# Will this change to a Trainium2 kernel pass its check?

The kernel runs 3 model parts in a row (jina, sd15, granite350) on the 8 cores of one Trainium2 chip. It is written with Tile and Bass and kept as a source tree under src/, which a build step joins into one file. The check builds it, runs it in the instruction-level simulator with the race detector on, and compares the outputs with a reference. The source before the change passes.

## The change

~~~diff
--- a/src/common/consts.py
+++ b/src/common/consts.py
@@ -9,27 +9,27 @@
     c = SimpleNamespace()
     c.eye, c.ones = r.place("eye", [128, 128]), r.place("ones", [128, 128])
     c.ramp = r.place("ramp", [128, 128], F32)
-    c.sign = r.place("sign", [128, 1], F32)
-    c.sign_row, c.own_row = r.place("sign_row", [1, 1], F32), r.place("own_row", [1, 4])
+    c.shift = r.place("shift", [128, 2], F32)
+    c.shift_row, c.own_row = r.place("shift_row", [1, 2], F32), r.place("own_row", [1, 5])
     c.eps = {e: r.place(f"eps{e}", [128, 1], F32) for e in (1e-05, 1e-06)}
     c.raw = [r.place(f"vec_raw{i}", [128, 128]) for i in range(2)]
     c.vec = [r.place(f"vec{i}", [128, 128], F32) for i in range(2)]
     return c
 def load_own(k):
     c = k.const
-    sign = k.nc.inline_tensor(np.array([[1.0], [-1.0]], np.float32), name="sign_table")
+    shift = k.nc.inline_tensor(np.array([[0.0, 1.0], [-1.0, 0.0]], np.float32), name="parity_table")
     k.stream.load("load_own", [
-        (c.sign_row, c.sign_row[:], sign[bass.ds(k.parity, 1), :]), (c.own_row, c.own_row[:, 0:3], k.ins["jina_slope"][:].unsqueeze(0)),
+        (c.shift_row, c.shift_row[:], shift[bass.ds(k.parity, 1), :]), (c.own_row, c.own_row[:, 0:3], k.ins["jina_slope"][:].unsqueeze(0)),
     ])
 def spread_own(k, bank):
     c, slope = k.const, k.jina.slope
-    with Section(k, "own", c.sign_row, c.own_row, c.ones, c.sign, slope, bank) as s:
-        d = s.dve(k.dve.tensor_copy(out=c.own_row[:, 3:4], in_=c.sign_row[:]))
+    with Section(k, "own", c.shift_row, c.own_row, c.ones, c.shift, slope, bank) as s:
+        d = s.dve(k.dve.tensor_copy(out=c.own_row[:, 3:5], in_=c.shift_row[:]))
         k.pe.wait_ge(s.DVE, d)
-        n = s.pe(k.pe.matmul(bank[:, 0:4], lhsT=c.ones[0:1, :], rhs=c.own_row[:], start=True, stop=True))
+        n = s.pe(k.pe.matmul(bank[:, 0:5], lhsT=c.ones[0:1, :], rhs=c.own_row[:], start=True, stop=True))
         k.dve.wait_ge(s.PE, n)
         s.dve(k.dve.tensor_scalar(out=slope[:], in0=bank[:, 0:3], scalar1=-1.0, scalar2=None, op0=ALU.mult))
-        s.dve(k.dve.tensor_copy(out=c.sign[:], in_=bank[:, 3:4]))
+        s.dve(k.dve.tensor_copy(out=c.shift[:], in_=bank[:, 3:5]))
 def make(k):
     c = k.const
     with Section(k, "consts", *c.eps.values()) as s:
--- a/src/jina/attend.py
+++ b/src/jina/attend.py
@@ -4,12 +4,12 @@
 from src.common.section import Section
 ACT, ALU = mybir.ActivationFunctionType, mybir.AluOpType
 def gaps(k):
-    t = k.jina
-    with Section(k, "j_gaps", t.gap, k.const.sign) as s:
+    t, shift = k.jina, k.const.shift
+    with Section(k, "j_gaps", t.gap, shift) as s:
         n = s.pool(k.pool.iota(t.gap[:], [[0, 2], [2, 640]], base=-512, channel_multiplier=-2, allow_small_or_imprecise_dtypes=True))
         k.act.wait_ge(s.POOL, n)
-        s.act(k.act.activation(out=t.gap[:, 0, :], in_=t.gap[:, 0, :], func=ACT.Abs))
-        s.act(k.act.activation(out=t.gap[:, 1, :], in_=t.gap[:, 1, :], func=ACT.Abs, bias=k.const.sign[:]))
+        for i in range(2):
+            s.act(k.act.activation(out=t.gap[:, i, :], in_=t.gap[:, i, :], func=ACT.Abs, bias=shift[:, i : i + 1]))
 def biases(k):
     t = k.jina
     with Section(k, "j_bias", t.gap, t.slope, *t.bias) as s:
--- a/src/jina/load.py
+++ b/src/jina/load.py
@@ -8,9 +8,7 @@
 def positions(k):
     t = k.jina
     x = k.ins["jina_x"][:, :].rearrange("(s p two) f -> two s p f", two=2, p=128)
-    mine, other = (x[bass.ds(at, 1)][0] for at in (k.parity, k.sp.snap(1 - k.parity)))
-    slots = [(t.x[i], t.x[i][:], (mine if i < 3 else other)[i % 3]) for i in range(6)]
-    k.stream.load("j_load_x", slots)
+    k.stream.load("j_load_x", [(t.x[i], t.x[i][:], x[i // 3, i % 3]) for i in range(6)])
 def others(k):
     t = k.jina
     k.stream.load("j_load_wqv", [_weight(k, t.wq, "q"), _weight(k, t.wv, "v")])
--- a/src/jina/qkv.py
+++ b/src/jina/qkv.py
@@ -1,4 +1,4 @@
-from concourse import mybir
+from concourse import bass, mybir
 from src.common import mm, vectors
 from src.common.section import Section
 ACT, ALU = mybir.ActivationFunctionType, mybir.AluOpType
@@ -9,10 +9,10 @@
 def keys(k):
     t = k.jina
     with Section(k, "j_keys", t.x_t, t.wk, k.ps.P0) as s:
-        s.pe(_features(k, k.ps.P0, t.wk, 0, 128, 768))
+        s.pe(_keys(k, k.ps.P0, 0, 128))
 def project(k):
     t, ps = k.jina, k.ps
-    used = (t.x_t, t.wq, t.wk, t.wv, t.k_ab, t.k_c, t.q_ab, t.q_c, t.v, k.const.vec[0], ps.P0, ps.P1, ps.b4, ps.b5, ps.b6, ps.b7)
+    used = (t.x_t, t.wq, t.wk, t.k_ab, t.k_c, t.q_ab, t.q_c, k.const.vec[0], ps.P0, ps.P1, ps.b4, ps.b5)
     with Section(k, "j_qkv", *used) as s:
         _project(k, s)
 def _turn(k, s):
@@ -31,32 +31,37 @@
         else:
             k.dve.wait_ge(s.PE, n)
             free.append((s.DVE, s.dve(k.dve.tensor_copy(out=dst, in_=src))))
-def _features(k, ps, w, lo, hi, n):
+def _keys(k, ps, lo, hi):
     t = k.jina
-    for a in range(0, n, 512):
-        b = min(n, a + 512)
-        last = mm.acc(k, ps[0 : hi - lo, a:b], ((w[:, f, lo:hi], t.x_t[:, f, a:b]) for f in range(6)))
+    for a, b in ((0, 512), (512, 768)):
+        last = mm.acc(k, ps[0 : hi - lo, a:b], ((t.wk[:, f, lo:hi], t.x_t[:, f, a:b]) for f in range(6)))
     return last
+def _queries(k, ps, lo, hi):
+    t = k.jina
+    mine = bass.ds(k.pe_parity * 384, 384)
+    return mm.acc(k, ps[0 : hi - lo, 0:384], ((t.wq[:, f, lo:hi], t.x_t[:, f, mine]) for f in range(6)))
 def _project(k, s):
     t, ps = k.jina, k.ps
     col = lambda name, i, rows: vectors.column(k, name, i, rows)
     s.dve(k.dve.tensor_scalar(out=t.k_ab[:], in0=ps.P0[:, 0:768], scalar1=col("jina_b_k", 0, 128), scalar2=None, op0=ALU.add))
-    n = s.pe(_features(k, ps.b4, t.wq, 0, 128, 384))
+    n = s.pe(_queries(k, ps.b4, 0, 128))
     k.dve.wait_ge(s.PE, n)
-    q = s.dve(k.dve.tensor_scalar(out=t.q_ab[:], in0=ps.b4[:, 0:384], scalar1=col("jina_b_q", 0, 128), scalar2=0.125, op0=ALU.add, op1=ALU.mult))
-    n = s.pe(_features(k, ps.P1, t.wk, 128, 192, 768))
+    s.dve(k.dve.tensor_scalar(out=t.q_ab[:], in0=ps.b4[:, 0:384], scalar1=col("jina_b_q", 0, 128), scalar2=0.125, op0=ALU.add, op1=ALU.mult))
+    n = s.pe(_keys(k, ps.P1, 128, 192))
     k.act.wait_ge(s.PE, n)
     s.act(k.act.activation(out=t.k_c[:], in_=ps.P1[0:64, 0:768], func=ACT.Identity, bias=col("jina_b_k", 1, 64)))
-    n = s.pe(_features(k, ps.b5, t.wq, 128, 192, 384))
+    n = s.pe(_queries(k, ps.b5, 128, 192))
     k.dve.wait_ge(s.PE, n)
     s.dve(k.dve.tensor_scalar(out=t.q_c[:], in0=ps.b5[0:64, 0:384], scalar1=col("jina_b_q", 1, 64), scalar2=0.125, op0=ALU.add, op1=ALU.mult))
-    for i, bank in enumerate((ps.b6, ps.b7, ps.b4)):
-        if bank is ps.b4:
-            k.pe.wait_ge(s.DVE, q)
-        for j in range(2):
-            block = slice(128 * (2 * i + j), 128 * (2 * i + j) + 128)
-            last = mm.acc(k, bank[:, 192 * j : 192 * j + 192], ((t.x_t[:, f, block], t.wv[:, f, :]) for f in range(6)))
-        n = s.pe(last)
-        k.act.wait_ge(s.PE, n)
-        s.act(k.act.copy(out=t.v[:, 2 * i : 2 * i + 2, :].rearrange("p a c -> p (a c)"), in_=bank[:, 0:384]))
+def values(k):
+    t, ps = k.jina, k.ps
+    banks = (ps.b6, ps.b7, ps.b5)
+    with Section(k, "j_values", t.x_t, t.wv, t.v, *banks) as s:
+        for i, bank in enumerate(banks):
+            for j in range(2):
+                block = slice(128 * (2 * i + j), 128 * (2 * i + j) + 128)
+                last = mm.acc(k, bank[:, 192 * j : 192 * j + 192], ((t.x_t[:, f, block], t.wv[:, f, :]) for f in range(6)))
+            n = s.pe(last)
+            k.act.wait_ge(s.PE, n)
+            s.act(k.act.copy(out=t.v[:, 2 * i : 2 * i + 2, :].rearrange("p a c -> p (a c)"), in_=bank[:, 0:384]))
 
--- a/src/schedule.py
+++ b/src/schedule.py
@@ -48,9 +48,10 @@
     k.dve.memset(t.wo_c[64:128], 0.0)
     for p in (t.crit, t.rest):
         k.dve.memset(p.mix[:], 0.0)
+    k.pe_parity = k.pe.snap(k.pe.partition_id() & 1)
+    j_load.positions(k)
     k.pid = k.sp.partition_id()
     k.parity = k.sp.snap(k.pid & 1)
-    j_load.positions(k)
     consts.load_own(k)
     j_load.others(k)
     vectors.load(k, name(jina.VECTORS)[:3], "act")
@@ -88,6 +89,8 @@
             j_attend.scores(k, u[n + 1], pair[(n + 1) % 2])
         if n < 9:
             j_attend.weigh(k, u[n], pair[n % 2])
+        if n == 0:
+            j_qkv.values(k)
         if 1 <= n < 10:
             j_attend.invert(k, u[n - 1])
             j_attend.turn(k, u[n - 1])
@@ -113,14 +116,13 @@
     banks = (ps.b7[:], 0), (ps.P1[:, 0:512], 0), (ps.P1[:, 512:1024], 1)
     ffn.whole(k, j_mixer.net(k, crit), (ps.P1, ps.b6, ps.b7), banks, there)
     s_load.feed(k, there)
-    g_load.past_keys(k, 1, None)
     ffn.table(k, ffn.LOGS)
     exchange.scatter(k, crit.sums[:], crit.all[:])
     s_memory.make(k)
     exchange.gather(k, k.sd15.cross[:], k.sd15.pack[:], "side")
     vectors.make(k, 1, ps.b4)
     j_mixer.total(k, crit)
-    g_load.weights(k, "q", token.drop(k))
+    g_load.past_keys(k, 1, token.drop(k))
     _norm(k, j_mixer.job(k, crit, "m"), lambda: warm(k, ps.P1, 3, 512), lambda: None)
 def _sd15(k):
     t, ps, rest, crit = k.sd15, k.ps, k.jina.rest, k.jina.crit
@@ -134,39 +136,38 @@
     exchange.gather(k, rest.all[:], rest.x1_b[:].rearrange(FLAT), "side")
     s_own.residual(k, crit.y_t)
     s_own.scores(k)
-    g_load.weights(k, "kv", token.drop(k))
+    g_load.weights(k, "q", token.drop(k))
     turn(4)()
     s_own.values(k)
     exchange.scatter(k, sums, every)
     k.drip = ffn.drip(k, j_mixer.net(k, rest))
     ffn.table(k, ffn.TANH)
-    drip(9)()
+    drip(36)()
     ffn.table(k, ffn.LOGS)
     s_cross.total(k)
-    g_load.weights(k, "o", token.drop(k))
+    g_load.weights(k, "kvo", token.drop(k))
     norm.layer(k, s_cross.job(k, "c"))
     s_cross.add_bias(k, "sd15_b_co")
     s_cross.scores(k)
-    ffn.table(k, ffn.TANH)
-    drip(3)()
+    turn(2)()
     s_cross.values(k)
-    ffn.table(k, ffn.LOGS)
     s_cross.project(k)
-    g_keys.rotation(k)
     norm.layer(k, s_cross.job(k, "m"))
+    exchange.gather(k, every, t.h[:].rearrange(FLAT))
     rows_out.turn(k, crit.y_t, crit.y, 6, 32, ps.P0)
-    exchange.gather(k, every, t.h[:].rearrange(FLAT))
     rows_out.send(k, "j_crit", crit.y, 32, 768, k.outs[0][0:256, :])
     ffn.table(k, ffn.TANH)
     s_cross.add_bias(k, "sd15_b_down")
     j_mixer.add_bias(k, rest)
-    drip(12)()
+    drip(18)()
     there = token.new(k)
     ffn.whole(k, s_feed.net(k), (ps.P1, ps.b6, ps.b7), ((ps.b7[:], 0), (ps.P1[:, 0:512], 0), (ps.P1[:, 512:1024], 1)), there)
     g_load.past_values(k, 0, 3, there)
     exchange.scatter(k, sums, every)
-    drip(12)()
-    ffn.table(k, ffn.LOGS)
+    exchange.scatter(k, rest.sums[:], rest.all[:], "side")
+    ffn.table(k, ffn.LOGS)
+    g_keys.rotation(k)
+    _keys(k, 4, (ps.P0, 0), (ps.b4, 0), (ps.b5, 0))
     s_feed.total(k)
     g_load.past_values(k, 3, 4, token.drop(k))
     g_load.weights(k, ("gate", "up", "down"), None)
@@ -174,33 +175,27 @@
     t, ps, rest, crit = k.granite, k.ps, k.jina.rest, k.jina.crit
     every, sums = t.all[:, :, 0:128], t.sums[:, :, 0:128]
     g_project.start(k, k.sd15.y_t)
-    _keys(k, 2, (ps.P0, 0), (ps.b7, 0))
     norm.rms(k, g_project.job(k, "a"))
-    _keys(k, 2, (ps.P0, 0), (ps.b7, 0))
+    rows_out.turn(k, k.sd15.y_t, k.sd15.y, 5, 32, ps.P0)
+    rows_out.send(k, "s", k.sd15.y, 32, 640, k.outs[1][:, :])
     g_project.project(k)
-    _keys(k, 2, (ps.P0, 0), (ps.b7, 0))
-    _drip(k, 3)
     g_attend.scores(k)
-    _drip(k, 6)
+    j_mixer.total(k, rest)
     g_attend.weights(k)
-    _drip(k, 9)
-    exchange.scatter(k, rest.sums[:], rest.all[:], "side")
+    norm.center(k, j_mixer.job(k, rest, "m"))
     g_attend.values(k)
-    rows_out.turn(k, k.sd15.y_t, k.sd15.y, 5, 32, ps.P0)
+    norm.finish(k, j_mixer.job(k, rest, "m"))
     g_feed.out_project(k)
     norm.rms(k, g_project.job(k, "m"))
     exchange.gather(k, every, t.h[:].rearrange(FLAT))
-    rows_out.send(k, "s", k.sd15.y, 32, 640, k.outs[1][:, :])
-    ffn.table(k, ffn.TANH)
-    j_mixer.total(k, rest)
-    norm.center(k, j_mixer.job(k, rest, "m"))
+    ffn.table(k, ffn.TANH)
+    rows_out.turn(k, rest.y_t, rest.y, 6, 64, ps.P0)
+    rows_out.send(k, "j_rest", rest.y, 64, 768, k.outs[0][256:768, :])
+    warm(k, ps.b7, 4)
     ffn.whole(k, g_feed.net(k), (ps.P1, ps.b6, ps.b7), ((ps.b6[:], 0), (ps.b7[:], 0)))
     exchange.scatter(k, sums, every)
-    ffn.table(k, ffn.LOGS)
-    norm.finish(k, j_mixer.job(k, rest, "m"))
-    rows_out.turn(k, rest.y_t, rest.y, 6, 64, ps.P0)
+    warm(k, ps.P0, 5)
     g_feed.total(k)
     rows_out.turn(k, t.y_t, t.y, 8, 16, ps.P1)
     rows_out.send(k, "g", t.y, 16, 1024, k.outs[2][:, :], parity=False, stream=None)
-    rows_out.send(k, "j_rest", rest.y, 64, 768, k.outs[0][256:768, :])
 
~~~

## Review

The diff moves loads, splits the value projection of jina into its own section and reorders the schedule. What does the first part of src/schedule.py set up, and which steps stand around positions and load_own?

~~~text
$ cat -n src/schedule.py | sed -n '1,80p'
1	from src.common import consts, exchange, ffn, norm, rows_out, token, vectors
2	from src.common.ctx import Ctx
3	from src.common.warm import warm
4	from src.granite import attend as g_attend
5	from src.granite import config as granite
6	from src.granite import feed as g_feed
7	from src.granite import keys as g_keys
8	from src.granite import load as g_load
9	from src.granite import plan as g_plan
10	from src.granite import project as g_project
11	from src.jina import attend as j_attend
12	from src.jina import config as jina
13	from src.jina import load as j_load
14	from src.jina import mixer as j_mixer
15	from src.jina import plan as j_plan
16	from src.jina import qkv as j_qkv
17	from src.sd15 import config as sd15
18	from src.sd15 import cross as s_cross
19	from src.sd15 import feed as s_feed
20	from src.sd15 import load as s_load
21	from src.sd15 import memory as s_memory
22	from src.sd15 import own as s_own
23	from src.sd15 import plan as s_plan
24	FLAT = "p m r -> p (m r)"
25	def run(tc, ins, outs):
26	    k = Ctx(tc, ins, outs)
27	    k.const = consts.place(k.arena)
28	    k.jina = j_plan.place(k.arena)
29	    k.sd15 = s_plan.place(k.arena, k.jina)
30	    k.granite = g_plan.place(k.arena, k.jina)
31	    k.vec_rows = vectors.table(jina.VECTORS, sd15.VECTORS + granite.VECTORS)
32	    with tc.manual_schedule():
33	        _begin(k)
34	        _jina(k)
35	        _sd15(k)
36	        _granite(k)
37	def _norm(k, job, gap, rest):
38	    norm.center(k, job)
39	    gap()
40	    norm.finish(k, job)
41	    rest()
42	def _begin(k):
43	    name = lambda layer: [n for n, _ in layer]
44	    t, ps = k.jina, k.ps
45	    j_load.keys(k)
46	    consts.make(k)
47	    k.dve.memset(k.sd15.wcq[:, :, 640:688], 0.0)
48	    k.dve.memset(t.wo_c[64:128], 0.0)
49	    for p in (t.crit, t.rest):
50	        k.dve.memset(p.mix[:], 0.0)
51	    k.pid = k.sp.partition_id()
52	    k.parity = k.sp.snap(k.pid & 1)
53	    j_load.positions(k)
54	    consts.load_own(k)
55	    j_load.others(k)
56	    vectors.load(k, name(jina.VECTORS)[:3], "act")
57	    ffn.table(k, ffn.LOGS)
58	    warm(k, ps.b7, 10)
59	    vectors.load(k, name(jina.VECTORS)[3:], "sp")
60	    j_qkv.turn(k)
61	    j_qkv.keys(k)
62	    consts.spread_own(k, ps.b6)
63	    j_attend.gaps(k)
64	    vectors.make(k, 0, ps.b7)
65	    j_load.own(k)
66	    s_load.memory(k)
67	    s_load.own(k, None)
68	    vectors.load(k, name(sd15.VECTORS + granite.VECTORS), "sp")
69	    g_keys.shift_table(k)
70	    s_load.cross(k, None)
71	    j_qkv.project(k)
72	    j_attend.biases(k)
73	    j_mixer.own_rows(k)
74	    g_load.past_keys(k, 0, None)
75	def _keys(k, n, *banks):
76	    for i in range(n):
77	        k.keys.send(banks[i % len(banks)])
78	def _drip(k, n):
79	    for _ in range(n):
80	        next(k.drip, None)
~~~

Lines 1 to 80 of src/schedule.py gave the begin order before the change. What order do the phases after line 80 of src/schedule.py give to loads, exchanges, drips and outputs before the change?

~~~text
$ cat -n src/schedule.py | sed -n '81,160p'
81	def _attention(k):
82	    crit, rest = k.jina.crit, k.jina.rest
83	    u = j_attend.units(crit, 0) + j_attend.units(rest, 3)
84	    pair = (k.ps.P0, k.ps.P1)
85	    j_attend.scores(k, u[0], pair[0])
86	    for n in range(11):
87	        if n < 8:
88	            j_attend.scores(k, u[n + 1], pair[(n + 1) % 2])
89	        if n < 9:
90	            j_attend.weigh(k, u[n], pair[n % 2])
91	        if 1 <= n < 10:
92	            j_attend.invert(k, u[n - 1])
93	            j_attend.turn(k, u[n - 1])
94	        if n >= 2:
95	            j_attend.mix(k, u[n - 2])
96	        if n == 4:
97	            exchange.scatter(k, crit.mix_in[:], crit.mix[:])
98	def _jina(k):
99	    t, ps = k.jina, k.ps
100	    crit, rest = t.crit, t.rest
101	    k.keys = g_keys.drip(k)
102	    next(k.keys)
103	    _attention(k)
104	    j_mixer.project(k, crit)
105	    _norm(k, j_mixer.job(k, crit, "a"), lambda: warm(k, ps.P1, 3, 512), lambda: warm(k, ps.P1, 2, 512))
106	    exchange.gather(k, crit.all[:], crit.x1_b[:].rearrange(FLAT))
107	    exchange.scatter(k, rest.mix_in[:], rest.mix[:], "side")
108	    ffn.table(k, ffn.TANH)
109	    j_mixer.add_bias(k, crit)
110	    _keys(k, 6, (ps.P0, 0), (ps.b4, 0), (ps.b5, 0))
111	    warm(k, ps.P0, 3)
112	    there = token.new(k)
113	    banks = (ps.b7[:], 0), (ps.P1[:, 0:512], 0), (ps.P1[:, 512:1024], 1)
114	    ffn.whole(k, j_mixer.net(k, crit), (ps.P1, ps.b6, ps.b7), banks, there)
115	    s_load.feed(k, there)
116	    g_load.past_keys(k, 1, None)
117	    ffn.table(k, ffn.LOGS)
118	    exchange.scatter(k, crit.sums[:], crit.all[:])
119	    s_memory.make(k)
120	    exchange.gather(k, k.sd15.cross[:], k.sd15.pack[:], "side")
121	    vectors.make(k, 1, ps.b4)
122	    j_mixer.total(k, crit)
123	    g_load.weights(k, "q", token.drop(k))
124	    _norm(k, j_mixer.job(k, crit, "m"), lambda: warm(k, ps.P1, 3, 512), lambda: None)
125	def _sd15(k):
126	    t, ps, rest, crit = k.sd15, k.ps, k.jina.rest, k.jina.crit
127	    every, sums = t.all[:, :, 0:160], t.sums[:, :, 0:160]
128	    turn = lambda n: lambda: _keys(k, n, (ps.P0, 0), (ps.b4, 0), (ps.b5, 0))
129	    drip = lambda n: lambda: _drip(k, n)
130	    _norm(k, s_own.first_job(k, crit.y_t), lambda: warm(k, ps.P1, 3, 512), lambda: None)
131	    exchange.gather(k, every, t.h[:].rearrange(FLAT))
132	    j_mixer.project(k, rest)
133	    norm.layer(k, j_mixer.job(k, rest, "a"))
134	    exchange.gather(k, rest.all[:], rest.x1_b[:].rearrange(FLAT), "side")
135	    s_own.residual(k, crit.y_t)
136	    s_own.scores(k)
137	    g_load.weights(k, "kv", token.drop(k))
138	    turn(4)()
139	    s_own.values(k)
140	    exchange.scatter(k, sums, every)
141	    k.drip = ffn.drip(k, j_mixer.net(k, rest))
142	    ffn.table(k, ffn.TANH)
143	    drip(9)()
144	    ffn.table(k, ffn.LOGS)
145	    s_cross.total(k)
146	    g_load.weights(k, "o", token.drop(k))
147	    norm.layer(k, s_cross.job(k, "c"))
148	    s_cross.add_bias(k, "sd15_b_co")
149	    s_cross.scores(k)
150	    ffn.table(k, ffn.TANH)
151	    drip(3)()
152	    s_cross.values(k)
153	    ffn.table(k, ffn.LOGS)
154	    s_cross.project(k)
155	    g_keys.rotation(k)
156	    norm.layer(k, s_cross.job(k, "m"))
157	    rows_out.turn(k, crit.y_t, crit.y, 6, 32, ps.P0)
158	    exchange.gather(k, every, t.h[:].rearrange(FLAT))
159	    rows_out.send(k, "j_crit", crit.y, 32, 768, k.outs[0][0:256, :])
160	    ffn.table(k, ffn.TANH)
~~~

The order is printed up to the sd15 tail. Where do the arena blocks come from, and how does src/common/arena.py share bytes between tiles that live at different times?

~~~text
$ cat -n src/common/arena.py | sed -n '1,50p'
1	from types import SimpleNamespace
2	from concourse import mybir
3	F32, BF16 = mybir.dt.float32, mybir.dt.bfloat16
4	SIZE = 212768
5	BANK = 512
6	KB = 1024
7	MAP = {
8	    "const": (0, 6),
9	    "jina_weights": (6, 27),
10	    "granite_feed": (6, 12),
11	    "tokens": (33, 0.25),
12	    "jina_rows": (33.25, 59.75),
13	    "jina_attn": (93, 66),
14	    "sd15_rows": (93, 6.25),
15	    "granite_past": (99.25, 16),
16	    "granite_wq": (119, 16),
17	    "granite_wo": (135, 16),
18	    "granite_wkv": (151, 8),
19	    "sd15_weights": (159, 31),
20	    "granite_values": (159, 16),
21	    "granite_rows": (176, 13),
22	    "granite_rotation": (206, 1.75),
23	    "granite_keys": (190, 16),
24	}
25	class Region:
26	    def __init__(self, arena, start, size):
27	        self.arena, self.start, self.size, self.used = arena, start, size, 0
28	    def place(self, name, shape, dtype=BF16):
29	        nbytes = 4 if dtype == F32 else 2
30	        for n in shape[1:]:
31	            nbytes *= n
32	        at = self.used
33	        self.used = -(-(at + nbytes) // 32) * 32
34	        assert self.used <= self.size, f"{name}: {self.used} bytes, the region has {self.size}"
35	        return self.arena.nc.alloc_sbuf_tensor_at(name, list(shape), dtype, offset=self.arena.base + self.start + at)
36	class Arena:
37	    def __init__(self, nc):
38	        self.nc = nc
39	        self.base = -(-nc.sbuf_base // 32) * 32
40	        nc.alloc_sbuf_tensor("arena", [128, SIZE], mybir.dt.uint8)
41	        self.ps = SimpleNamespace()
42	        for i in range(2):
43	            setattr(self.ps, f"P{i}", nc.alloc_psum_tensor(f"P{i}", [128, 2 * BANK], F32))
44	        for i in range(4, 8):
45	            setattr(self.ps, f"b{i}", nc.alloc_psum_tensor(f"b{i}", [128, BANK], F32))
46	        self.consts, self.tokens = self.region("const"), self.region("tokens")
47	    def region(self, name, skip=0):
48	        start, size = (int(n * KB) for n in MAP[name])
49	        assert start + size <= SIZE, name
50	        return Region(self, start + skip, size - skip)
~~~

The arena lines place tensors at fixed offsets from regions of MAP; jina_attn spans KB 93 to 159, over sd15_rows, granite_past, granite_wq, granite_wo and granite_wkv. Which jina tiles does src/jina/plan.py lay over one another, given that x_t and wv now live until the values section?

~~~text
$ cat -n src/jina/plan.py | sed -n '1,55p'
1	from types import SimpleNamespace
2	from src.common.arena import F32
3	from src.jina.config import CRIT, D, HIDDEN, REST, TILES
4	def place(arena):
5	    t = SimpleNamespace(crit=SimpleNamespace(part=CRIT), rest=SimpleNamespace(part=REST))
6	    _attention(t, arena.region("jina_attn"))
7	    w = arena.region("jina_weights")
8	    t.wo_ab, t.wo_c = (w.place(f"j_wo_{x}", [128, 4, D]) for x in ("ab", "c"))
9	    t.w_gate, t.w_up = (w.place(f"j_w_{x}", [128, TILES, HIDDEN]) for x in ("gate", "up"))
10	    t.w_down = w.place("j_w_down", [128, HIDDEN // 128, D])
11	    r = arena.region("jina_rows")
12	    for p in (t.crit, t.rest):
13	        _rows(p, r)
14	        _feed(p, r)
15	    t.xo = r.place("j_xo", [96, D])
16	    t.xo_t = r.place("j_xo_t", [128, TILES, 96], F32)
17	    t.y_s = r.place("s_y", [32, 640])
18	    return t
19	def _attention(t, r):
20	    t.x = [r.place(f"j_x{i}", [128, D]) for i in range(6)]
21	    t.x_t = r.place("j_x_t", [128, TILES, D])
22	    t.wq, t.wk, t.wv = (r.place(f"j_w{x}", [128, TILES, 192]) for x in "qkv")
23	    at = r.used
24	    t.gap = r.place("j_gap", [128, 2, 640], F32)
25	    after, r.used = r.used, at
26	    third = r.place("j_s2", [128, D], F32), r.place("j_p2", [128, D])
27	    r.used = after
28	    t.slope = r.place("j_slope", [128, 3], F32)
29	    t.bias = [r.place(f"j_bias{c}", [128, 2, 640], F32) for c in range(3)]
30	    t.k_ab, t.k_c = r.place("j_k_ab", [128, D]), r.place("j_k_c", [64, D])
31	    t.q_ab, t.q_c = r.place("j_q_ab", [128, 384]), r.place("j_q_c", [64, 384])
32	    t.v = r.place("j_v", [128, 6, 192])
33	    t.s = [*(r.place(f"j_s{i}", [128, D], F32) for i in range(2)), third[0]]
34	    t.p = [*(r.place(f"j_p{i}", [128, D]) for i in range(2)), third[1]]
35	    t.pt = [r.place(f"j_pt{i}", [128, D]) for i in range(2)]
36	    t.diag = [r.place(f"j_diag{i}", [128, 128]) for i in range(2)]
37	    t.low, t.sum, t.inv = ([r.place(f"j_{x}{i}", [128, 1], F32) for i in range(3)] for x in ("low", "sum", "inv"))
38	def _rows(p, r):
39	    n, rows = p.part.name, p.part.rows
40	    p.mix = r.place(f"j_mix_{n}", [128, 8, rows])
41	    p.mix_in = r.place(f"j_mix_in_{n}", [128, 8, rows])
42	    p.x1 = r.place(f"j_x1_{n}", [128, TILES, rows], F32)
43	    p.x1_b = r.place(f"j_x1_b_{n}", [128, TILES, rows])
44	    p.all = r.place(f"j_all_{n}", [128, 8, TILES * rows])
45	    p.sums = r.place(f"j_sums_{n}", [128, 8, TILES * rows])
46	    p.y_t = r.place(f"j_y_t_{n}", [128, TILES, rows])
47	    p.y = r.place(f"j_y_{n}", [rows, D])
48	    p.z, p.c, p.w = (r.place(f"j_{x}_{n}", [128, TILES, rows], F32) for x in "zcw")
49	    p.z_b, p.q = (r.place(f"j_{x}_{n}", [128, TILES, rows]) for x in ("z_b", "q"))
50	    p.r = r.place(f"j_r_{n}", [128, 2, rows], F32)
51	def _feed(p, r):
52	    n, rows = p.part.name, p.part.count
53	    p.scratch = r.used
54	    p.big = [[r.place(f"j_f{i}{j}_{n}", [128, rows], F32) for i in range(3)] for j in range(2 if rows == 256 else 1)]
55	    p.hid = [r.place(f"j_hid{m}_{n}", [128, rows]) for m in range(3)]
~~~

The keys drip is now emptied inside sd15, with four more sends after rotation. How many sends does src/granite/keys.py offer, and which tiles and tensors does each use?

~~~text
$ cat -n src/granite/keys.py | sed -n '1,36p'
1	import numpy as np
2	from concourse import mybir
3	from src.common import mm, vectors
4	from src.common.section import Section
5	ALU = mybir.AluOpType
6	def drip(k):
7	    t, eye = k.granite, k.const.eye
8	    bank, at = yield
9	    for i in range(16):
10	        past, keys, first = t.past[i // 4], t.keys[i // 4], 4 * (i % 4)
11	        with Section(k, "g_keys", past, keys, eye, bank) as s:
12	            for j in range(4):
13	                last = mm.turn(k, bank[:, at + 128 * j : at + 128 * j + 128], past[:, first + j, :], eye[:])
14	            n = s.pe(last)
15	            dst, src = keys[:, first : first + 4, :].rearrange("p i c -> p (i c)"), bank[:, at : at + 512]
16	            if i % 2:
17	                k.act.wait_ge(s.PE, n)
18	                s.act(k.act.copy(out=dst, in_=src))
19	            else:
20	                k.dve.wait_ge(s.PE, n)
21	                s.dve(k.dve.tensor_copy(out=dst, in_=src))
22	        bank, at = yield
23	def shift_table(k):
24	    shift = np.zeros((128, 128), np.float32)
25	    for e in range(128):
26	        shift[e, e + 32 if e % 64 < 32 else e - 32] = 1.0 if e % 64 < 32 else -1.0
27	    table = k.nc.inline_tensor(shift, name="shift_table")
28	    k.stream.load("g_load_shift", [(k.granite.shift, k.granite.shift[:], table[:, :])])
29	def rotation(k):
30	    t, c = k.granite, k.const
31	    cos, sin = (vectors.column(k, f"granite350_{x}") for x in ("cos", "sin"))
32	    with Section(k, "g_rotation", t.rot, t.shift, t.q2, c.eye, c.vec[1]) as s:
33	        d = s.dve(k.dve.tensor_scalar(out=t.shift[:], in0=t.shift[:], scalar1=sin, scalar2=None, op0=ALU.mult))
34	        k.dve.wait_ge(s.DVE, d)
35	        s.dve(k.dve.scalar_tensor_tensor(out=t.rot[:], in0=c.eye[:], scalar=cos, in1=t.shift[:], op0=ALU.mult, op1=ALU.add))
36	        s.dve(k.dve.memset(t.q2[:], 0.0))
~~~

The keys drip has 16 sends, and 6 plus 4 plus 2 plus 4 in the changed order reach 16; keys.py lines 9 to 13 index 16 pairs per past tile. Where do past, keys and the granite weights lie, and which of them overlay jina tiles?

~~~text
$ cat -n src/granite/plan.py | sed -n '1,34p'
1	from types import SimpleNamespace
2	from src.common.arena import F32
3	from src.granite.config import B, D, HEADS, KV, PAIRS, TILES
4	def place(arena, jina):
5	    t = SimpleNamespace(all=jina.crit.all, sums=jina.crit.sums, big=jina.crit.big, hid=jina.crit.hid)
6	    t.wq = arena.region("granite_wq").place("g_wq", [128, TILES, D])
7	    w = arena.region("granite_wkv")
8	    t.wk, t.wv = (w.place(f"g_w{x}", [128, TILES, 256]) for x in "kv")
9	    f = arena.region("granite_feed")
10	    t.w_gate, t.w_up = (f.place(f"g_w_{x}", [128, TILES, 256]) for x in ("gate", "up"))
11	    t.w_down = f.place("g_w_down", [128, 2, D])
12	    past, keys, values = (arena.region(f"granite_{x}") for x in ("past", "keys", "values"))
13	    cut = lambda r, x: [r.place(f"g_{x}{i}", [128, PAIRS // 4, 128]) for i in range(4)]
14	    t.past = cut(past, "past")
15	    t.keys = cut(keys, "keys")
16	    t.values = cut(values, "values")
17	    t.wo = arena.region("granite_wo").place("g_wo", [128, TILES, D])
18	    r = arena.region("granite_rotation")
19	    t.rot, t.shift = r.place("g_rot", [128, 128]), r.place("g_shift", [128, 128], F32)
20	    t.q2 = r.place("g_q2", [128, 2, B, HEADS])
21	    _rows(t, arena.region("granite_rows"))
22	    return t
23	def _rows(t, r):
24	    t.x, t.w = (r.place(f"g_{x}", [128, TILES, B], F32) for x in "xw")
25	    t.q, t.h, t.mix, t.y_t = (r.place(f"g_{x}", [128, TILES, B]) for x in ("q", "h", "mix", "y_t"))
26	    t.r = r.place("g_r", [128, 2, B], F32)
27	    t.qkv = r.place("g_qkv", [128, 12, B])
28	    t.k_new, t.v_new = (r.place(f"g_{x}_new", [64, B, KV], F32) for x in "kv")
29	    t.prod = r.place("g_prod", [64, B * HEADS])
30	    t.st, t.pt = r.place("g_st", [128, 512]), r.place("g_pt", [128, 2, B, HEADS])
31	    t.diag = [r.place(f"g_diag{i}", [128, 128]) for i in range(2)]
32	    t.low, t.high = r.place("g_low", [128, 2], F32), r.place("g_high", [128, 2])
33	    t.p_new, t.inv, t.add, t.odd = (r.place(f"g_{x}", [64, B * HEADS], F32) for x in ("p_new", "inv", "add", "odd"))
34	    t.y = r.place("g_y", [B, D])
~~~

The jina plan lays attention tiles in KB 93 to 159. Which destinations do the granite loads take?

~~~text
$ cat -n src/granite/load.py | sed -n '1,17p'
1	from src.common.stream import blocks
2	from src.granite.config import PAIRS
3	TILED = "(t p) c -> p t c"
4	STEP = PAIRS // 4
5	def _past(k, name, parts):
6	    src = k.ins[f"granite350_{name}_past"][:, :, :, :].rearrange("b h (p a) e -> p (b h) (a e)", a=2)
7	    return [(part, part[:], src[:, STEP * i : STEP * i + STEP, :]) for i, part in enumerate(parts)]
8	def _weight(k, w, name):
9	    return w, w[:], k.ins[f"granite350_w_{name}"][:, :].rearrange(TILED, p=128)
10	def past_keys(k, half, after):
11	    k.stream.load("g_load_keys", _past(k, "k", k.granite.past)[2 * half : 2 * half + 2], after=after)
12	def past_values(k, first, last, after):
13	    k.stream.load("g_load_values", _past(k, "v", k.granite.values)[first:last], after=after)
14	def weights(k, names, after):
15	    t = k.granite
16	    tensors = {"q": t.wq, "k": t.wk, "v": t.wv, "o": t.wo, "gate": t.w_gate, "up": t.w_up, "down": t.w_down}
17	    k.stream.load("g_load_w", [load for x in names for load in blocks(*_weight(k, tensors[x], x))], after=after)
~~~

The plans answer the layout: past starts at KB 99.25 and x_t follows six x tiles from KB 93, so past_keys at line 74 of src/schedule.py may overwrite x_t before values reads it. A past tile takes 16 by 128 by 2, so 4096 bytes; past0 and past1 span KB 99.25 to 107.25, and x_t KB 102 to 111. The hazards are x_t and past bytes; lost bank waits around rest total and norm; collectives on side; the dynamic PE slice; key drip counts. Which lines of docs/ say how manual_schedule orders accesses to overlapping SBUF tensors and which error a read of replaced bytes gives?

~~~text
$ grep -rnE '(overlap|stale|uninit|released|alias|replaced|last writer|alloc_sbuf_tensor_at)' docs
(library or docs, not printed)
~~~

The part of docs/trainium-docs/programming-models/02-tile.md on tile_critical with done and on manual_schedule is read next.

~~~text
$ cat -n docs/trainium-docs/programming-models/02-tile.md | sed -n '114,190p'
(library or docs, not printed)
~~~

The read Tile page says of sections with done= that tensors count as aliases if alloc_sbuf_tensor_at gave them bytes in common and the name passed for each was different, unless the kernel builds its own SBTensorHandle for one; except among the instructions within one body, Tile orders accesses to aliases as it does overlapping accesses to one tensor, even where their bytes differ. The first past load and values stand in two sections, so the load likely stays ahead of values. No line there names a refusal of stale reads. Does the lib hold a check that an alias's bytes were replaced before a read?

~~~text
$ grep -rnE '(alias.{0,60}(read|stale|refus|overwrit|error|raise)|(reads?|reading) .{0,60}(alias|shared bytes|another tile|other tile|reused)|tensor_id|shadow_mem|UninitializedRead|uninitialized_read|InvalidRead)' lib/concourse
(library or docs, not printed)
~~~

The lib result pointed to ShadowMemory in bass_interp_rust.pyi. Does that shadow memory keep an owner per byte or a written state?

~~~text
$ grep -rnE '(class (Py)?ShadowMemory|[Uu]ninit|owner|[Ss]hadow|different (memory )?(loc|alloc|tensor)|def (check|mark|record)_)' lib/concourse/bass_interp_rust.pyi
(library or docs, not printed)
~~~

The stub result showed a ShadowMemory class at line 446 of bass_interp_rust.pyi with a check for uninitialized reads. What do its members say about tensors that share bytes, such as replaced contents?

~~~text
$ cat -n lib/concourse/bass_interp_rust.pyi | sed -n '440,515p'
(library or docs, not printed)
~~~

The stub lines answer that, with check_uninitialized_reads at its default of True, reading bytes that were never written, or that another tensor wrote last, raises an error. Does the check stop on the read of x_t in the values section?

## Verdict

1. The change takes the value matmuls out of project and puts them in a values section, called inside _attention at n == 0. That section reads x_t. Before, project at schedule.py line 71 made the last read of x_t, ahead of past_keys(k, 0) at line 74; the diff leaves line 74 in place.
2. Bytes: jina_attn starts at KB 93; six x tiles of 768 * 2 = 1536 bytes end at KB 102; x_t takes 6 * 768 * 2 = 9216 bytes, KB 102 to 111. granite_past starts at KB 99.25 with 16 * 128 * 2 = 4096 bytes a tile, so past0 and past1 take KB 99.25 to 107.25. They share KB 102 to 107.25 with x_t.
3. The load is written between project and values and likely runs between them too, without a race or cycle on these bytes; the shared bytes of x_t then hold past keys.
4. By its stub, the interpreter's ShadowMemory, with check_uninitialized_reads at its default of True, raises on a read of bytes that another tensor wrote last. The first value matmul should stop there: bad read.
5. Closed: key sends are 6 + 4 + 2 + 4 = 16 as keys.py offers; the shift table (0, 1) and (-1, 0) matches the new key order.
6. Open, weighed lower: rest's total and norm among granite attention sections, side scatter order, the PE parity slice.

Forecast: bad read.

## The check

~~~text
tile_stack_jina_sd15_granite350.py: 36 modules, 1509 lines
E   concourse.bass_interp.WorkerFailure: Worker process crashed during simulation: 1 (exit code 1), 2 (exit code 1), 3 (exit code 1), 4 (exit code 1), 5 (exit code 1), 6 (exit code 1), 7 (exit code 1), 8 (exit code 1)
E   Worker 1 raised RuntimeError: Attempt to read data for sbuf tensor timed_kernel/j_x_t_112 (id: 25) accessed memory that's potentially conflicting with
E     - timed_kernel/g_past0_239 (debug: Some(OpDebugInfo(OpDebugInfoData { op_name: None, tensorizer_id: None, filename: Some("tile_stack_jina_sd15_granite350.py"), lineno: Some(38), bass_funcname: Some("common_arena__Region.place"), kernel_name: Some("test_tile_stack_jina_sd15_granite350:timed_kernel"), 
E    [len(self.mem_ids) = 195]
E   caused by RuntimeError: in instruction I-622: OpDebugInfo(OpDebugInfoData { op_name: None, tensorizer_id: None, filename: Some("tile_stack_jina_sd15_granite350.py"), lineno: Some(197), bass_funcname: Some("common_mm__acc"), kernel_name: Some("test_tile_stack_jina_sd15_granite350:timed_kernel"), 
E   (The other workers' errors are in this exception's `raised`, and on stderr.)
1 failed
~~~

## Finding the cause

The run stopped with the read of j_x_t on bytes in conflict with g_past0, in an instruction of mm acc. A likely cure puts the first past load behind the values section. Where do past_keys, values and the other granite loads stand in the changed src/schedule.py?

~~~text
$ grep -rnE '(g_load\.|j_qkv\.|own_rows|k\.keys|_keys\(k)' src/schedule.py
61:    j_qkv.turn(k)
62:    j_qkv.keys(k)
72:    j_qkv.project(k)
74:    j_mixer.own_rows(k)
75:    g_load.past_keys(k, 0, None)
76:def _keys(k, n, *banks):
78:        k.keys.send(banks[i % len(banks)])
93:            j_qkv.values(k)
104:    k.keys = g_keys.drip(k)
105:    next(k.keys)
113:    _keys(k, 6, (ps.P0, 0), (ps.b4, 0), (ps.b5, 0))
125:    g_load.past_keys(k, 1, token.drop(k))
130:    turn = lambda n: lambda: _keys(k, n, (ps.P0, 0), (ps.b4, 0), (ps.b5, 0))
139:    g_load.weights(k, "q", token.drop(k))
148:    g_load.weights(k, "kvo", token.drop(k))
165:    g_load.past_values(k, 0, 3, there)
170:    _keys(k, 4, (ps.P0, 0), (ps.b4, 0), (ps.b5, 0))
172:    g_load.past_values(k, 3, 4, token.drop(k))
173:    g_load.weights(k, ("gate", "up", "down"), None)
~~~

Rest's total is on P0 and its norm on b5. Whether the granite attention holds a live score in those banks was left open. Which banks do its scores, weights and values sections use?

~~~text
$ cat -n src/granite/attend.py | sed -n '1,80p'
1	from types import SimpleNamespace
2	from concourse import mybir
3	from src.common import mm
4	from src.common.section import Section
5	from src.granite.config import B, HEADS, KV, PAIRS, SCALE
6	ACT, ALU, AX = mybir.ActivationFunctionType, mybir.AluOpType, mybir.AxisListType
7	COLS = B * HEADS
8	def _views(k):
9	    ps = k.ps
10	    return SimpleNamespace(
11	        scores=ps.b7, new=ps.b6[0:64, 0:COLS], turned=ps.P1[:, 0:512], rows=ps.P1[:, 512:514], sums=ps.P1[0:64, 768:1024],
12	        mix=ps.P1[:, 0:512].rearrange("p (a i g) -> p a i g", a=2, g=4),
13	    )
14	def scores(k):
15	    t, ps, c, v = k.granite, k.ps, k.const, _views(k)
16	    with Section(k, "g_scores", *t.keys, t.q2, t.prod, t.st, *t.diag, t.low, t.high, c.eye, c.ones, ps.P1, ps.b6, ps.b7) as s:
17	        out = v.scores[:, 0:512].rearrange("p (a b h) -> p a b h", a=2, b=B)
18	        for i in range(PAIRS):
19	            b, h = divmod(i, KV)
20	            heads = slice(4 * h, 4 * h + 4)
21	            last = k.pe.matmul(out[:, :, b, heads], lhsT=t.keys[i // 16][:, i % 16, :], rhs=t.q2[:, :, b, heads], start=i == 0, stop=False, skip_group_check=True)
22	        n = s.pe(last)
23	        k.act.wait_ge(s.PE, n)
24	        a = s.act(k.act.copy(out=t.st[:], in_=v.scores[:]))
25	        for g in range(2):
26	            k.pe.matmul(v.rows[:, g : g + 1], lhsT=t.prod[:, 128 * g : 128 * g + 128], rhs=c.ones[0:64, 0:1], start=True, stop=True)
27	        k.pe.matmul(v.new, lhsT=c.ones[0:64, 0:64], rhs=t.prod[:], start=True, stop=False, skip_group_check=True)
28	        k.pe.wait_ge(s.ACT, a)
29	        for g in range(2):
30	            for parity in range(2):
31	                at = 256 * parity + 128 * g
32	                last = mm.turn(k, v.turned[:, 256 * g + 128 * parity :][:, 0:128], t.st[:, at : at + 128], c.eye[:])
33	        _maxima(k, s, s.pe(last), v.turned, v.rows)
34	def weights(k):
35	    t, ps, c, v = k.granite, k.ps, k.const, _views(k)
36	    with Section(k, "g_weights", *t.diag, t.pt, t.p_new, c.ones, ps.b6, ps.b7) as s:
37	        for g in range(2):
38	            for parity in range(2):
39	                at = 256 * parity + 128 * g
40	                last = k.pe.matmul(v.scores[:, at : at + 128], lhsT=c.ones[:], rhs=t.diag[g][:], start=False, stop=True, skip_group_check=True)
41	        n = s.pe(last)
42	        for g in range(2):
43	            last = k.pe.matmul(v.new[:, 128 * g : 128 * g + 128], lhsT=c.ones[:, 0:64], rhs=t.diag[g][:], start=False, stop=True, skip_group_check=True)
44	        m = s.pe(last)
45	        k.act.wait_ge(s.PE, n)
46	        a = s.act(k.act.activation(out=t.pt[:].rearrange("p a b h -> p (a b h)"), in_=v.scores[:], func=ACT.Exp, scale=SCALE))
47	        s.out(s.ACT, a, t.pt)
48	        k.act.wait_ge(s.PE, m)
49	        s.act(k.act.activation(out=t.p_new[:], in_=v.new, func=ACT.Exp, scale=SCALE))
50	def values(k):
51	    t, c, v = k.granite, k.const, _views(k)
52	    with Section(k, "g_values", *t.values, t.pt, t.p_new, t.inv, t.add, t.odd, t.v_new, t.mix, c.ones, k.ps.P1) as s:
53	        for i in range(PAIRS):
54	            b, h = divmod(i, KV)
55	            last = k.pe.matmul(v.mix[:, :, i], lhsT=t.values[i // 16][:, i % 16, :], rhs=t.pt[:, :, b, 4 * h : 4 * h + 4], start=True, stop=True)
56	        m = s.pe(last)
57	        n = s.pe(mm.acc(k, v.sums, ((c.ones[:, 0:64], t.pt[:, parity].rearrange("p b h -> p (b h)")) for parity in range(2))))
58	        _normalize(k, s, n, m, v.mix, v.sums)
59	def _maxima(k, s, at, turned, rows):
60	    t = k.granite
61	    k.dve.wait_ge(s.PE, at)
62	    d = s.dve(k.dve.tensor_reduce(out=t.low[:], in_=turned.rearrange("p (g n) -> p g n", g=2), axis=AX.X, op=ALU.max))
63	    k.dve.wait_ge(s.DVE, d)
64	    d = s.dve(k.dve.tensor_tensor(out=t.high[:], in0=t.low[:], in1=rows, op=ALU.max))
65	    k.dve.wait_ge(s.DVE, d)
66	    d = s.dve(k.dve.tensor_scalar(out=t.low[:], in0=t.high[:], scalar1=-1.0, scalar2=None, op0=ALU.mult))
67	    k.dve.wait_ge(s.DVE, d)
68	    for g in range(2):
69	        s.dve(k.dve.tensor_scalar(out=t.diag[g][:], in0=k.const.eye[:], scalar1=t.low[:, g : g + 1], scalar2=None, op0=ALU.mult))
70	def _normalize(k, s, n, m, mix, sums):
71	    t = k.granite
72	    value = t.v_new[:].rearrange("p b h -> p (b h)").unsqueeze(2).to_broadcast([64, 64, 4])
73	    quads = lambda ap: ap.rearrange("p (q g) -> p q g", g=4)
74	    d = s.dve(k.dve.tensor_tensor(out=quads(t.add[:]), in0=quads(t.p_new[:]), in1=value, op=ALU.mult))
75	    k.act.wait_ge(s.PE, m)
76	    a = s.act(k.act.copy(out=quads(t.odd[:]), in_=mix[64:128, 1]))
77	    k.dve.wait_ge(s.PE, m)
78	    k.dve.wait_ge(s.DVE, d)
79	    d = s.dve(k.dve.tensor_tensor(out=quads(t.add[:]), in0=mix[0:64, 0], in1=quads(t.add[:]), op=ALU.add))
80	    k.dve.wait_ge(s.PE, n)
~~~

The changed _attention contains the values call. What are the exact lines around it and around the end of _begin, so that the load can be placed?

~~~text
$ cat -n src/schedule.py | sed -n '62,130p'
62	    j_qkv.keys(k)
63	    consts.spread_own(k, ps.b6)
64	    j_attend.gaps(k)
65	    vectors.make(k, 0, ps.b7)
66	    j_load.own(k)
67	    s_load.memory(k)
68	    s_load.own(k, None)
69	    vectors.load(k, name(sd15.VECTORS + granite.VECTORS), "sp")
70	    g_keys.shift_table(k)
71	    s_load.cross(k, None)
72	    j_qkv.project(k)
73	    j_attend.biases(k)
74	    j_mixer.own_rows(k)
75	    g_load.past_keys(k, 0, None)
76	def _keys(k, n, *banks):
77	    for i in range(n):
78	        k.keys.send(banks[i % len(banks)])
79	def _drip(k, n):
80	    for _ in range(n):
81	        next(k.drip, None)
82	def _attention(k):
83	    crit, rest = k.jina.crit, k.jina.rest
84	    u = j_attend.units(crit, 0) + j_attend.units(rest, 3)
85	    pair = (k.ps.P0, k.ps.P1)
86	    j_attend.scores(k, u[0], pair[0])
87	    for n in range(11):
88	        if n < 8:
89	            j_attend.scores(k, u[n + 1], pair[(n + 1) % 2])
90	        if n < 9:
91	            j_attend.weigh(k, u[n], pair[n % 2])
92	        if n == 0:
93	            j_qkv.values(k)
94	        if 1 <= n < 10:
95	            j_attend.invert(k, u[n - 1])
96	            j_attend.turn(k, u[n - 1])
97	        if n >= 2:
98	            j_attend.mix(k, u[n - 2])
99	        if n == 4:
100	            exchange.scatter(k, crit.mix_in[:], crit.mix[:])
101	def _jina(k):
102	    t, ps = k.jina, k.ps
103	    crit, rest = t.crit, t.rest
104	    k.keys = g_keys.drip(k)
105	    next(k.keys)
106	    _attention(k)
107	    j_mixer.project(k, crit)
108	    _norm(k, j_mixer.job(k, crit, "a"), lambda: warm(k, ps.P1, 3, 512), lambda: warm(k, ps.P1, 2, 512))
109	    exchange.gather(k, crit.all[:], crit.x1_b[:].rearrange(FLAT))
110	    exchange.scatter(k, rest.mix_in[:], rest.mix[:], "side")
111	    ffn.table(k, ffn.TANH)
112	    j_mixer.add_bias(k, crit)
113	    _keys(k, 6, (ps.P0, 0), (ps.b4, 0), (ps.b5, 0))
114	    warm(k, ps.P0, 3)
115	    there = token.new(k)
116	    banks = (ps.b7[:], 0), (ps.P1[:, 0:512], 0), (ps.P1[:, 512:1024], 1)
117	    ffn.whole(k, j_mixer.net(k, crit), (ps.P1, ps.b6, ps.b7), banks, there)
118	    s_load.feed(k, there)
119	    ffn.table(k, ffn.LOGS)
120	    exchange.scatter(k, crit.sums[:], crit.all[:])
121	    s_memory.make(k)
122	    exchange.gather(k, k.sd15.cross[:], k.sd15.pack[:], "side")
123	    vectors.make(k, 1, ps.b4)
124	    j_mixer.total(k, crit)
125	    g_load.past_keys(k, 1, token.drop(k))
126	    _norm(k, j_mixer.job(k, crit, "m"), lambda: warm(k, ps.P1, 3, 512), lambda: None)
127	def _sd15(k):
128	    t, ps, rest, crit = k.sd15, k.ps, k.jina.rest, k.jina.crit
129	    every, sums = t.all[:, :, 0:160], t.sums[:, :, 0:160]
130	    turn = lambda n: lambda: _keys(k, n, (ps.P0, 0), (ps.b4, 0), (ps.b5, 0))
~~~

The center and finish calls of rest's norm now enclose the granite values section. Does src/common/norm.py keep sums in the job's bank between center and finish?

~~~text
$ cat -n src/common/norm.py | sed -n '1,51p'
1	from concourse import mybir
2	from src.common import mm, vectors
3	from src.common.section import Section
4	ACT, ALU = mybir.ActivationFunctionType, mybir.AluOpType
5	def _sums(k, ps, x, tiles):
6	    return mm.acc(k, ps, ((k.const.ones[:], x[:, m, :]) for m in range(tiles)))
7	def _wide(ap, j):
8	    return ap.unsqueeze(1).to_broadcast([128, j.tiles, j.n])
9	def center(k, j):
10	    t, mean = j.t, j.bank[:, 0 : j.n]
11	    with Section(k, "center", *j.src, t.c, t.w, t.q, j.bank, k.const.ones, vectors.tile_of(k, j.gain)) as s:
12	        p = s.pe(_sums(k, mean, j.z_b, j.tiles))
13	        k.dve.wait_ge(s.PE, p)
14	        d = s.dve(k.dve.scalar_tensor_tensor(out=t.c[:], in0=_wide(mean, j), scalar=-1.0 / j.dim, in1=j.z, op0=ALU.mult, op1=ALU.add))
15	        k.act.wait_ge(s.DVE, d)
16	        s.act(k.act.activation(out=t.q[:], in_=t.c[:], func=ACT.Square))
17	        k.dve.wait_ge(s.DVE, d)
18	        s.dve(k.dve.tensor_tensor(out=t.w[:], in0=t.c[:], in1=vectors.columns(k, j.gain, j.tiles, j.n), op=ALU.mult))
19	def _inverse(k, s, j, at=None):
20	    t, var = j.t, j.bank[:, 0 : j.n]
21	    if at:
22	        k.pe.wait_ge(s.ACT, at)
23	    p = s.pe(_sums(k, var, t.q, j.tiles))
24	    k.act.wait_ge(s.PE, p)
25	    a = s.act(k.act.activation(out=t.r[:, 0], in_=var, func=ACT.Ln, bias=k.const.eps[j.eps][:], scale=1.0 / j.dim))
26	    k.act.wait_ge(s.ACT, a)
27	    return s.act(k.act.activation(out=t.r[:, 1], in_=t.r[:, 0], func=ACT.Exp, scale=-0.5))
28	def finish(k, j):
29	    t = j.t
30	    with Section(k, "finish", t.w, t.q, t.r, t.c, j.bank, k.const.ones, k.const.eps[j.eps], vectors.tile_of(k, j.bias)) as s:
31	        a = _inverse(k, s, j)
32	        k.dve.wait_ge(s.ACT, a)
33	        d = s.dve(k.dve.tensor_tensor(out=t.c[:], in0=t.w[:], in1=_wide(t.r[:, 1], j), op=ALU.mult))
34	        k.dve.wait_ge(s.DVE, d)
35	        for out, tensor in j.outs:
36	            d = s.dve(k.dve.tensor_tensor(out=out, in0=t.c[:], in1=vectors.columns(k, j.bias, j.tiles, j.n), op=ALU.add))
37	            s.out(s.DVE, d, tensor)
38	def layer(k, j):
39	    center(k, j)
40	    finish(k, j)
41	def rms(k, j):
42	    t = j.t
43	    with Section(k, "rms", *j.src, t.w, t.q, t.r, j.bank, k.const.ones, k.const.eps[j.eps], vectors.tile_of(k, j.gain)) as s:
44	        a = s.act(k.act.activation(out=t.q[:], in_=j.z, func=ACT.Square))
45	        d = s.dve(k.dve.tensor_tensor(out=t.w[:], in0=j.z, in1=vectors.columns(k, j.gain, j.tiles, j.n), op=ALU.mult))
46	        a = _inverse(k, s, j, a)
47	        k.dve.wait_ge(s.ACT, a)
48	        k.dve.wait_ge(s.DVE, d)
49	        (out, tensor), = j.outs
50	        d = s.dve(k.dve.tensor_tensor(out=out, in0=t.w[:], in1=_wide(t.r[:, 1], j), op=ALU.mult))
51	        s.out(s.DVE, d, tensor)
~~~

The granite attention lines use P1, b6 and b7, while rest's total and norm use P0 and b5; center ends before finish, so these banks hold no conflict. The schedule lines place the first past load before values. Does the run pass once that load stands after the values section?

The message names a read of j_x_t on bytes in conflict with g_past0, in a matmul issued by mm.acc. x_t lies at KB 102 to 111 and past0 at KB 99.25 to 103.25. The change moved the value matmuls from project, line 72 of src/schedule.py, to the call of j_qkv.values at line 93. It left g_load.past_keys(k, 0, None) at line 75. In written order the load thus comes between the queries and keys, which read x_t, and the values, which also read it. The first value matmul then reads past keys in place of x_t. Added line 93, without a move of line 75, set it off.

~~~diff
--- a/src/schedule.py
+++ b/src/schedule.py
@@ -72,7 +72,6 @@
     j_qkv.project(k)
     j_attend.biases(k)
     j_mixer.own_rows(k)
-    g_load.past_keys(k, 0, None)
 def _keys(k, n, *banks):
     for i in range(n):
         k.keys.send(banks[i % len(banks)])
@@ -91,6 +90,7 @@
             j_attend.weigh(k, u[n], pair[n % 2])
         if n == 0:
             j_qkv.values(k)
+            g_load.past_keys(k, 0, None)
         if 1 <= n < 10:
             j_attend.invert(k, u[n - 1])
             j_attend.turn(k, u[n - 1])
~~~

The read of j_x_t should find its own bytes, since the load of past0 and past1 now follows the values section in written order. The six key sends of _jina come later still and should find loaded tiles. The check likely passes; what remains unread, such as the PE parity slice, could still fail.

~~~text
tile_stack_jina_sd15_granite350.py: 36 modules, 1509 lines
Relative error of output 0 in the simulator: 3.979e-03
Relative error of output 1 in the simulator: 7.113e-03
Relative error of output 2 in the simulator: 7.384e-03
1 passed
~~~

The fix was run again with one part left out at a time (lines of the changed kernel):
- src/schedule.py:75: needed; without it: E   concourse.bass_interp.WorkerFailure: Worker process crashed during simulation: 1 (exit code 1), 2 (exit code 1), 3 (exit code 1), 4 (exit code 1), 5 (exit code 1), 6 (exit code 1), 7 (exit code 1)
- src/schedule.py:94: needed; without it: E   concourse.bass_interp.WorkerFailure: Worker process crashed during simulation: 1 (exit code 1), 2 (exit code 1), 3 (exit code 1), 4 (exit code 1), 5 (exit code 1), 6 (exit code 1), 7 (exit code 1)

## Why

src/common/arena.py and the plans of jina and granite put x_t on KB 102 to 111, and past0 and past1 on KB 99.25 to 107.25. The change moved the value matmuls from project to j_qkv.values inside _attention but left the first past load in _begin, so that load was written ahead of those reads of x_t. The run stopped on a read of j_x_t in conflict with g_past0, in an instruction from mm.acc. With the load moved behind j_qkv.values, the check passed; with either half of that move left out, it failed. The runs do not isolate past1's share. In the source before the change and in the version that passed, the first past load was written behind the last section that reads x_t; in the version that failed on j_x_t, ahead of it.

Read before the verdict: src/schedule.py:1-80, src/schedule.py:81-160, src/common/arena.py:1-50, src/jina/plan.py:1-55, src/granite/keys.py:1-36, src/granite/plan.py:1-34, src/granite/load.py:1-17, docs/trainium-docs/programming-models/02-tile.md:114-190, lib/concourse/bass_interp_rust.pyi:440-515.
